# Will this change to a Trainium2 kernel pass its check?

The kernel runs 3 model parts in a row (fastc, vitl, phimoe) on the 8 cores of one Trainium2 chip. It is written with Tile and Bass and kept as a source tree under src/, which a build step joins into one file. The check builds it, runs it in the instruction-level simulator with the race detector on, and compares the outputs with a reference. The source before the change passes.

## The change

~~~diff
--- a/src/common/consts.py
+++ b/src/common/consts.py
@@ -8,20 +8,20 @@
         self.pick = at("pick", [128, 4, WIDE], BF16)
         self.half = at("half", [128, 8], F32)
         self.tops = at("tops", [128, 4, 128], BF16)
-    def make(self, m):
+    def make(self, m, done):
         g, pool = m.nc.gpsimd, m.pool
         pool.wait(pool.did(g.memset(self.ident[:, :], 0.0)))
         first = pool.did(g.affine_select(out=self.ident[:, :], in_=self.ident[:, :], compare_op=ALU.not_equal, fill=1.0, base=0,
                                          pattern=[[-1, 128]], channel_multiplier=1))
-        pool.did(g.memset(self.half[:, :], -0.5))
-        pool.did(g.memset(self.tops[:, :, :], 0.0))
+        done.at(first, self.ident)
+        done.at(pool.did(g.memset(self.half[:, :], -0.5)), self.half)
         pool.wait(pool.did(g.memset(self.pick[:, :, :], 0.0)))
-        pool.did(g.affine_select(out=self.pick[:, :, :], in_=self.pick[:, :, :], compare_op=ALU.not_equal, fill=1.0, base=0,
-                                 pattern=[[-32, 4], [0, WIDE]], channel_multiplier=1))
+        done.at(pool.did(g.affine_select(out=self.pick[:, :, :], in_=self.pick[:, :, :], compare_op=ALU.not_equal, fill=1.0, base=0,
+                                         pattern=[[-32, 4], [0, WIDE]], channel_multiplier=1)), self.pick)
         pool.wait(first)
-        pool.did(g.tensor_scalar(self.minus[:, :], self.ident[:, :], -1.0, None, ALU.mult))
-    def all(self):
-        return [self.ident, self.minus, self.pick, self.half, self.tops]
+        done.at(pool.did(g.tensor_scalar(self.minus[:, :], self.ident[:, :], -1.0, None, ALU.mult)), self.minus, self.ident)
+    def make_rest(self, m, done):
+        done.at(m.pool.did(m.nc.gpsimd.memset(self.tops[:, :, :], 0.0)), self.tops)
 def add_row(m, out, rows, j, n, first=True, last=False):
     return m.nc.tensor.matmul(out, lhsT=m.const.pick[:, j, 0:n], rhs=rows, start=first, stop=last)
 
--- a/src/fastc/start.py
+++ b/src/fastc/start.py
@@ -47,20 +47,21 @@
         load_first(m, f, done)
         load_rest(m, f, done, stream)
     with section(m, "constants") as done:
-        f.norm.clear(m)
-        m.const.make(m)
-        for t in (*(x[:, :] for x in f.norm.xn), f.mix_got[:, :, :]):
-            m.pool.did(nc.gpsimd.memset(t, 0.0))
-        done.pool = [*m.const.all(), f.norm.mv, f.mix_got]
+        cleared = f.norm.clear(m)
+        m.const.make(m, done)
         for x in f.norm.xn:
-            done.at(m.pool.now(), x)
+            done.at(pool.did(nc.gpsimd.memset(x[:, :], 0.0)), x)
+        m.const.make_rest(m, done)
+        done.at(pool.did(nc.gpsimd.memset(f.mix_got[:, :, :], 0.0)), f.mix_got)
+        done.at(cleared, f.norm.mv)
     with section(m, "first_norm") as done:
-        keep_warm(m, 11)
+        act.did(nc.scalar.activation(out=f.rinv[:, 0:1], in_=m.const.half[0:ROWS, 0:1], func=ACT.Silu))
+        done.at(f.early.turn(m, 5), f.early.cols, m.arena.pairs[2])
+        keep_warm(m, 8)
         pe.did(nc.tensor.matmul(m.arena.bank(0)[:, 0:128], lhsT=m.const.ident[:, :], rhs=m.const.ident[:, :], start=True, stop=True))
-        act.did(nc.scalar.activation(out=f.rinv[:, 0:1], in_=m.const.half[0:ROWS, 0:1], func=ACT.Silu))
         for g, t in enumerate(f.norm.norm_both(m, [lambda g=g: (f.xin[:, g, :], None) for g in range(GROUPS)], EPS)):
             done.at(t, f.norm.xn[g])
-        done.pe = [m.const.ident, m.const.pick, m.arena.pairs[0]]
+        done.pe = [f.early.rows, m.const.ident, m.const.pick, m.arena.pairs[0], m.arena.pairs[2]]
         done.act = [m.const.half, f.rinv]
         done.dve = [f.xin, *f.norm.own()]
         done.pool = [m.const.half, f.norm.mv, f.norm.rstd]
@@ -68,12 +69,10 @@
     def __init__(self, m, f):
         self.m, self.f = m, f
     def before(self):
-        m, f = self.m, self.f
-        ticks = [c.turn(m, bank, scaled) for c, bank, scaled in ((f.early, 5, ()), (f.taps, 4, (("taps", 0, 36, 0.5),)))]
-        m.act.wait(ticks[0])
-        m.dve.wait(ticks[1])
+        pass
     def emit(self):
         m, f, nc, dve = self.m, self.f, self.m.nc, self.m.dve
+        dve.wait(f.taps.turn(m, 4, (("taps", 0, 36, 0.5),)))
         for k in range(4):
             for j in range(TAPS):
                 dve.did(nc.vector.tensor_scalar(f.diag[:, k, j, :], m.const.ident[:, :], f.taps("taps", 4 * j + k), None, ALU.mult))
@@ -108,7 +107,7 @@
         act.did(nc.scalar.copy(out=f.trigT[:, :, :].rearrange("p j t -> p (j t)"), in_=m.arena.bank16(1)[:, 0 : 2 * OWN]))
     def last(self, done):
         f, m = self.f, self.m
-        done.pe += [f.early.rows, f.taps.rows, f.late.rows, f.trig]
+        done.pe += [f.taps.rows, f.late.rows, f.trig]
         done.at(self.wqk, f.wqk, f.wq, f.wk)
         done.act += [f.trig, f.angles, f.late.cols, f.trigT, m.arena.pairs[0]]
         done.at(self.made, f.diag, f.taps.cols, m.const.ident, m.const.minus, f.rot, f.qT, f.kT, f.V)
--- a/src/schedule.py
+++ b/src/schedule.py
@@ -24,7 +24,7 @@
 from src.vitl.state import Vitl
 def fastc(m, f, v, h, stream):
     start(m, f, stream)
-    ffn(m, f, f.xin, "f1", f.f1up, f.f1down, Meanwhile(m, f), then_norm(m, f, EPS), 3)
+    ffn(m, f, f.xin, "f1", f.f1up, f.f1down, Meanwhile(m, f), then_norm(m, f, EPS), 5)
     with opened(m, [f.qT[0:64, :], f.kT[0:64, :]], 2) as cc:
         queries_keys(m, f)
         cc.send(*to_heads(f))
~~~

## Review

The change reorders constant making, moves column turning and raises the last argument of the first ffn call from 3 to 5. It leaves open what section, done.at and the tick objects do. Which lines under src/ define section, at, did, now, wait, turn, own and clear?

~~~text
$ grep -rnE 'def (section|hold|at|did|now|wait|turn|own|clear|norm_both|keep_warm|ffn|then_norm|bank|bank16|load|make)\b' src
src/vitl/state.py:48:    def load(self, m, done):
src/common/warm.py:8:def keep_warm(m, n, bank=0):
src/common/arena.py:10:    def at(self, name, shape, dtype):
src/common/arena.py:22:    def bank(self, i):
src/common/arena.py:24:    def bank16(self, i):
src/common/engines.py:5:    def did(self, ins):
src/common/engines.py:9:    def wait(self, *ticks):
src/common/engines.py:17:    def now(self):
src/common/engines.py:22:    def at(self, tick, *tensors):
src/common/engines.py:26:def section(m, name):
src/common/stream.py:4:def hold(m, tensors):
src/common/stream.py:20:    def load(self, name, slot, tensor, moves):
src/common/consts.py:11:    def make(self, m):
src/common/columns.py:13:    def load(self, m, done, queue, more=()):
src/common/columns.py:19:    def turn(self, m, bank, scaled=(), line=None):
src/common/norms.py:11:    def clear(self, m):
src/common/norms.py:30:    def norm_both(self, m, made, eps):
src/common/norms.py:38:    def own(self):
src/phimoe/state.py:53:    def load(self, m, done):
src/build.py:158:def load(name):
src/fastc/ffn.py:21:def ffn(m, f, x, tag, up, down, meanwhile, tail, warm, now=(0, 1)):
src/fastc/ffn.py:60:def then_norm(m, f, eps):
~~~

The grep placed section, did, wait, now and at in src/common/engines.py, and turn in src/common/columns.py. How does did number ticks, what does wait emit, and how does section publish the per-tensor ticks given by at?

~~~text
$ cat -n src/common/engines.py | sed -n '1,60p'
1	from contextlib import contextmanager
2	class Line:
3	    def __init__(self, sem, engine):
4	        self.engine, self.sem, self.n, self.seen = engine, sem, 0, {}
5	    def did(self, ins):
6	        ins.then_inc(self.sem, 1)
7	        self.n += 1
8	        return self, self.n
9	    def wait(self, *ticks):
10	        for tick in ticks:
11	            if tick is None:
12	                continue
13	            line, n = tick
14	            if self.seen.get(line, 0) < n:
15	                self.engine.wait_ge(line.sem, n)
16	                self.seen[line] = n
17	    def now(self):
18	        return self, self.n
19	class Done:
20	    def __init__(self):
21	        self.pe, self.act, self.dve, self.pool, self.more = [], [], [], [], {}
22	    def at(self, tick, *tensors):
23	        line, n = tick
24	        self.more.setdefault((line.sem, n), []).extend(tensors)
25	@contextmanager
26	def section(m, name):
27	    lines = {"pe": m.pe, "act": m.act, "dve": m.dve, "pool": m.pool}
28	    for line in lines.values():
29	        line.n, line.seen = 0, {}
30	    done, table = Done(), {}
31	    with m.tc.tile_critical(name=name, done=table):
32	        yield done
33	        for key, line in lines.items():
34	            tensors = getattr(done, key)
35	            assert line.n > 0 or not tensors, (name, key)
36	            if line.n:
37	                table.setdefault((line.sem, line.n), []).extend(whole(t) for t in tensors)
38	        for key, tensors in done.more.items():
39	            table.setdefault(key, []).extend(whole(t) for t in tensors)
40	def whole(t):
41	    return t[(slice(None),) * len(t.shape)]
42	class Banks:
43	    def __init__(self, m, banks):
44	        self.m, self.banks, self.turn, self.free = m, banks, 0, {}
45	    def take(self):
46	        b = self.banks[self.turn % len(self.banks)]
47	        self.turn += 1
48	        self.m.pe.wait(self.free.get(b))
49	        return b
50	    def give(self, b, tick):
51	        self.free[b] = tick
~~~

The lines show that section zeroes each Line count, opens m.tc.tile_critical with a table keyed by semaphore and count, and adds every at entry to it. What does clear in src/common/norms.py return, and what does norm_both wait for?

~~~text
$ cat -n src/common/norms.py | sed -n '1,80p'
1	from src.common.names import ACT, ALU, BF16, F32
2	class Norm:
3	    def __init__(self, m, name, rows, groups, width, first=0):
4	        self.rows, self.groups, self.width, self.p = rows, groups, width, slice(first, first + rows)
5	        self.parts = max(1, width // 512)
6	        at = m.arena.at
7	        self.stats = at(name + "_stats", [128, groups, self.parts, 6], F32)
8	        self.mv = at(name + "_mv", [128, groups, 2], F32)
9	        self.rstd = at(name + "_rstd", [128, groups], F32)
10	        self.xn = [at(f"{name}_xn{g}", [128, width], BF16) for g in range(groups)]
11	    def clear(self, m):
12	        return m.pool.did(m.nc.gpsimd.memset(self.mv[:, :, :], 1.0))
13	    def part(self, m, g, c, x, ready):
14	        m.dve.wait(ready)
15	        self.last = m.dve.did(m.nc.vector.bn_stats(out=self.stats[self.p, g, c, :], in_=x))
16	    def measure(self, m, g, eps):
17	        nc, dve, pool, p = m.nc, m.dve, m.pool, self.p
18	        dve.wait(self.last)
19	        dve.wait(dve.did(nc.vector.bn_aggr(out=self.mv[p, g, :], in_=self.stats[p, g, :, :])))
20	        pool.wait(dve.did(nc.vector.tensor_scalar(self.mv[p, g, 1:2], self.mv[p, g, 1:2], eps, None, ALU.add)))
21	        return pool.did(nc.gpsimd.tensor_tensor(self.rstd[:, g : g + 1], self.mv[:, g, 1:2], m.const.half[:, 0:1], ALU.pow))
22	    def rows_of(self, g):
23	        return self.mv[self.p, g, 0:1], self.rstd[self.p, g : g + 1]
24	    def apply(self, m, g, x, eps, root=None):
25	        m.dve.wait(root or self.measure(m, g, eps))
26	        return m.dve.did(m.nc.vector.tensor_scalar(self.xn[g][self.p, :], x, *self.rows_of(g), ALU.subtract, ALU.mult))
27	    def norm(self, m, g, x, eps, ready):
28	        self.part(m, g, 0, x, ready)
29	        return self.apply(m, g, x, eps)
30	    def norm_both(self, m, made, eps):
31	        x0, t = made[0]()
32	        self.part(m, 0, 0, x0, t)
33	        root = self.measure(m, 0, eps)
34	        x1, t1 = made[1]()
35	        first = self.apply(m, 0, x0, eps, root)
36	        self.part(m, 1, 0, x1, t1)
37	        return [first, self.apply(m, 1, x1, eps)]
38	    def own(self):
39	        return [self.stats, self.mv, self.rstd]
40	def in_turn(tiles, alone=False):
41	    half = tiles // 2
42	    return list(range(tiles)) if alone else [k for j in range(half) for k in (half + j, j)]
43	class Turner:
44	    def __init__(self, m, done, home, rows, p=None):
45	        self.m, self.done, self.home, self.rows, self.p, self.free = m, done, home, rows, p or slice(0, 128), [None, None]
46	        self.pitch = self.p.stop - self.p.start
47	    def flip(self, src, tiles, xn=None):
48	        m, half, ticks = self.m, tiles // 2, []
49	        for i in range(2):
50	            m.pe.wait(xn, self.free[i])
51	            for j in range(half):
52	                to = m.arena.bank16(6 + i)[:, j * self.pitch : (j + 1) * self.pitch]
53	                t = m.nc.tensor.transpose(to, src(i * half + j), m.const.ident[self.p, self.p])
54	            ticks.append(m.pe.did(t))
55	        self.flipped = ticks
56	        return ticks
57	    def _bank(self, i, half):
58	        return self.m.arena.bank16(6 + i)[:, 0 : half * self.pitch].rearrange("p (k t) -> p k t", t=self.pitch)
59	    def plain(self, out, tiles, cols=None):
60	        m, half, ticks, cols = self.m, tiles // 2, [], cols or slice(0, self.rows)
61	        for i, line in enumerate((m.act, m.dve)):
62	            line.wait(self.flipped[i])
63	            src, dst = self._bank(i, half)[:, :, cols], out[:, i * half : (i + 1) * half, :]
64	            self.free[i] = line.did(m.nc.scalar.copy(out=dst, in_=src) if i == 0 else m.nc.vector.tensor_copy(out=dst, in_=src))
65	            ticks += [self.free[i]] * half
66	            self.done.at(self.free[i], m.arena.pairs[3], self.home)
67	        return ticks
68	    def scaled(self, out, tiles, gain, bias, func=ACT.Identity, alone=False):
69	        m, half, ticks = self.m, tiles // 2, []
70	        for i in range(2):
71	            by_act = i == 0 or alone or func != ACT.Identity
72	            line = m.act if by_act else m.dve
73	            line.wait(self.flipped[i])
74	            for j in range(half):
75	                k, src = i * half + j, self._bank(i, half)[:, j, 0 : self.rows]
76	                if by_act:
77	                    t = m.nc.scalar.activation(out=out[:, k, :], in_=src, func=func, scale=gain(k), bias=bias(k))
78	                else:
79	                    t = m.nc.vector.tensor_scalar(out[:, k, :], src, gain(k), bias(k), ALU.mult, ALU.add)
80	                ticks.append(line.did(t))
~~~

The lines show that clear returns the tick of the mv memset, and that norm_both runs DVE and pool steps ordered by ticks. What does turn in src/common/columns.py issue, which engine copies by default, which bank does it use, and what tick does it return?

~~~text
$ cat -n src/common/columns.py | sed -n '1,60p'
1	from src.common.names import BF16, F32
2	class Columns:
3	    def __init__(self, m, name, vectors, spare=0):
4	        self.at, rows = {}, 0
5	        for key, v in vectors:
6	            self.at[key] = rows
7	            rows += v.shape[0] // 128
8	        rows += spare
9	        assert rows <= 128
10	        self.name, self.vectors, self.n = name, vectors, rows
11	        self.rows = m.arena.at(name + "_rows", [128, 128], BF16)
12	        self.cols = m.arena.at(name + "_cols", [128, rows], F32)
13	    def load(self, m, done, queue, more=()):
14	        moves = [(self.rows[self.at[k] : self.at[k] + v.shape[0] // 128, :], v.rearrange("(k p) -> k p", p=128)) for k, v in self.vectors]
15	        sem = m.tc.alloc_semaphore("in_" + self.name)
16	        for out, src in [*moves, *more]:
17	            queue.dma_start(out=out, in_=src).then_inc(sem, 16)
18	        done.more[(sem, 16 * (len(moves) + len(more)))] = [self.rows]
19	    def turn(self, m, bank, scaled=(), line=None):
20	        out = m.arena.bank16(bank)[:, 0 : self.n]
21	        t = m.pe.did(m.nc.tensor.transpose(out, self.rows[0 : self.n, :], m.const.ident[0 : self.n, 0 : self.n]))
22	        if line is m.act:
23	            m.act.wait(t)
24	            return m.act.did(m.nc.scalar.copy(out=self.cols[:, :], in_=out))
25	        m.dve.wait(t)
26	        t = m.dve.did(m.nc.vector.tensor_copy(out=self.cols[:, :], in_=out))
27	        for key, k, n, factor in scaled:
28	            m.dve.wait(t)
29	            c = self.cols[:, self.at[key] + k : self.at[key] + k + n]
30	            t = m.dve.did(m.nc.vector.tensor_scalar(c, c, factor, None, m.alu.mult))
31	        return t
32	    def __call__(self, key, k=0):
33	        c = self.at[key] + k
34	        return self.cols[:, c : c + 1]
~~~

The lines show that turn transposes rows on PE into a given 16-bit bank, copies on DVE by default, and returns the last DVE tick. How does src/common/arena.py map bank, bank16 and pairs, and to which pair does bank 5 belong?

~~~text
$ cat -n src/common/arena.py | sed -n '1,60p'
1	from src.common.memory import FIXED_AT, PLAN, RING_AT, SLAB, SLOT, verify
2	from src.common.names import BF16, F32
3	BANK = 512
4	class Arena:
5	    def __init__(self, nc):
6	        self.nc, self.sizes = nc, {}
7	        self.base = (nc.sbuf_base + 31) // 32 * 32
8	        self.slab = nc.alloc_sbuf_tensor("slab", [128, SLAB // 4], F32)
9	        self.pairs = [nc.alloc_psum_tensor(f"banks{2 * i}{2 * i + 1}", [128, 2, BANK], F32) for i in range(4)]
10	    def at(self, name, shape, dtype):
11	        size = 4 if dtype == F32 else 2
12	        for n in shape[1:]:
13	            size *= n
14	        self.sizes[name] = size
15	        return self.nc.alloc_sbuf_tensor_at(name, shape, dtype, offset=self.base + PLAN[name][0])
16	    def on(self, name, shape, dtype, offset):
17	        assert RING_AT <= offset < FIXED_AT + SLOT
18	        return self.nc.alloc_sbuf_tensor_at(name, shape, dtype, offset=self.base + offset)
19	    def check(self):
20	        assert self.sizes.keys() == PLAN.keys(), self.sizes.keys() ^ PLAN.keys()
21	        verify(self.sizes)
22	    def bank(self, i):
23	        return self.pairs[i // 2][:, i % 2, :]
24	    def bank16(self, i):
25	        return self.bank(i).bitcast(BF16)
~~~

The lines show that bank 5 is half of pairs[2], and that tiles lie at fixed offsets in PLAN. Which banks, column reads and waits does ffn in src/fastc/ffn.py use, and where does it call before and emit?

~~~text
$ cat -n src/fastc/ffn.py | sed -n '1,80p'
1	from src.common.consts import add_row
2	from src.common.engines import Banks, section
3	from src.common.names import ACT, ALU
4	from src.common.norms import Turner, in_turn
5	from src.common.warm import keep_warm
6	from src.fastc.config import GROUPS, HIDDEN, ROWS
7	def add_bias(m, out, rows, r, n):
8	    return m.nc.tensor.matmul(out, lhsT=rows[:, :], rhs=m.const.ident[:, r : r + 1].to_broadcast([128, n]), start=False, stop=True)
9	def up_tiles(m, f, up, tag, hT, banks):
10	    nc, pe, act, ticks = m.nc, m.pe, m.act, []
11	    for t in range(16):
12	        b, w, c = banks.take(), up[t * len(up) // 16], t * 128 % (HIDDEN // len(up))
13	        ps = m.arena.bank(b)[:, 0 : GROUPS * ROWS].rearrange("p (g t) -> p g t", g=GROUPS)
14	        for i, k in enumerate(in_turn(4)):
15	            pe.wait(hT[0][k], hT[1][k])
16	            last = nc.tensor.matmul(ps, lhsT=w[:, k, c : c + 128], rhs=f.hT[:, :, k, :], start=i == 0, stop=i == 3)
17	        act.wait(pe.did(last))
18	        ticks.append(act.did(nc.scalar.activation(out=f.hid[:, :, t, :], in_=ps, func=ACT.Silu, bias=f.cols(f"b_{tag}up", t))))
19	        banks.give(b, ticks[t])
20	    return ticks
21	def ffn(m, f, x, tag, up, down, meanwhile, tail, warm, now=(0, 1)):
22	    nc, pe, act, s = m.nc, m.pe, m.act, f.norm
23	    rows, columns = 16 // len(down), f.early if tag == "f1" else f.late
24	    row, at = f.row("b_" + tag + "down")
25	    with section(m, "ffn_" + tag) as done:
26	        meanwhile.before()
27	        turner, hT = Turner(m, done, f.hT, ROWS), []
28	        for g in range(GROUPS):
29	            turner.flip(lambda k: s.xn[g][:, 128 * k : 128 * k + 128], 4)
30	            done.at(pe.now(), s.xn[g])
31	            keep_warm(m, 3 if g else warm, 3)
32	            hT.append(turner.scaled(f.hT[:, g, :, :], 4, lambda k: f.cols("g_" + tag, k), lambda k: f.cols("b_" + tag, k), alone=g == 0))
33	        meanwhile.emit()
34	        hid = up_tiles(m, f, up, tag, hT, Banks(m, (0, 1, 2, 3)))
35	        meanwhile.later(hid[1])
36	        done.at(pe.now(), f.hT, m.arena.pairs[0], m.arena.pairs[1])
37	        done.at(act.now(), m.arena.pairs[0], m.arena.pairs[1])
38	        for g in range(GROUPS):
39	            ps = m.arena.bank(4 + g)[0:ROWS, :]
40	            add_row(m, ps, row, at, ROWS)
41	            for k in range(16):
42	                pe.wait(hid[k])
43	                last = nc.tensor.matmul(ps, lhsT=f.hid[:, g, k, :], rhs=down[k // rows][:, k % rows, :], start=False, stop=k == 15)
44	            made = pe.did(last)
45	            if g in now:
46	                join(m, f, done, x, g, made, tail)
47	            if g == 0:
48	                meanwhile.between()
49	        meanwhile.end()
50	        done.pe += [*up, *down, f.rows, m.const.ident, m.const.pick, f.hid, m.arena.pairs[2]]
51	        done.act += [columns.cols, f.hid]
52	        done.dve += [f.x, *s.own(), columns.cols]
53	        done.pool += [s.rstd, s.mv, m.const.half]
54	        meanwhile.last(done)
55	def join(m, f, done, x, g, made, tail):
56	    m.dve.wait(made)
57	    t = m.dve.did(m.nc.vector.scalar_tensor_tensor(f.x[:, g, :], m.arena.bank(4 + g)[0:ROWS, :], 0.5, x[:, g, :], ALU.mult, ALU.add))
58	    done.at(t, m.arena.pairs[2], x.tensor if hasattr(x, "tensor") else x)
59	    tail(done, g, t)
60	def then_norm(m, f, eps):
61	    def tail(done, g, tick):
62	        done.at(f.norm.norm(m, g, f.x[:, g, :], eps, tick), f.norm.xn[g])
63	    return tail
~~~

The lines show the hazards: bank 4 is copied by DVE in emit() and then overwritten by add_row at line 40 on PE, whose DVE waits through hT come from ticks before emit(). Other points to check are early.cols read on ACT without before(), the memory of early.cols, and repeated table entries for const.ident. Which pages describe when the race detector reports a read and a later write on another engine?

~~~text
$ grep -rnE 'race (detect|condition|check)|data race|[Rr]ace detector|detect_race|RaceDetect|write.after.read' docs
(library or docs, not printed)
~~~

The grep answered: docs/trainium-docs/memories/02-psum.md line 206 says that the simulator's race detector reports unordered accesses of two engines to one PSUM bank and quadrant, whatever their bytes; that leaves bank 4 exposed if PE learns no later DVE tick. Next hazard is memory, since the change writes early.cols in first_norm: where does PLAN in src/common/memory.py place it, and do other entries alive at start cover that byte or the bytes behind it?

~~~text
$ cat -n src/common/memory.py | sed -n '1,60p'
1	STAGES = ("start", "ffn1", "heads", "attend", "conv", "ffn2", "out",
2	          "enter", "vattend", "keys", "project", "mlp",
3	          "pattend", "leave")
4	SLAB = 212_000
5	RING_AT, SLOT, RING = 61_440, 16_384, 8
6	FIXED_AT = RING_AT + RING * SLOT
7	PLAN = {
8	    "ident": (0, "start", "leave"),
9	    "minus": (256, "start", "keys"),
10	    "pick": (512, "start", "project"),
11	    "half": (1856, "start", "pattend"),
12	    "fc_early_rows": (2048, "start", "ffn1"),
13	    "fc_taps_rows": (3072, "start", "ffn1"),
14	    "fc_rows": (2432, "start", "heads"),
15	    "fc_bias_rows": (4096, "start", "ffn2"),
16	    "fc_angles": (9216, "start", "ffn1"),
17	    "fc_mix_got": (16000, "start", "conv"),
18	    "fc_n_stats": (18048, "start", "out"),
19	    "fc_n_mv": (18112, "start", "out"),
20	    "fc_n_rstd": (18144, "start", "out"),
21	    "fc_n_xn0": (18176, "start", "out"),
22	    "fc_n_xn1": (19200, "start", "out"),
23	    "fc_mask": (32704, "start", "conv"),
24	    "fc_xin": (32768, "start", "ffn1"),
25	    "fc_rinv": (60896, "start", "attend"),
26	    "tops": (210976, "start", "vattend"),
27	    "fc_early_cols": (2304, "ffn1", "ffn1"),
28	    "fc_cols": (2688, "ffn1", "ffn2"),
29	    "fc_taps_cols": (3328, "ffn1", "ffn1"),
30	    "fc_trig": (8192, "ffn1", "ffn1"),
31	    "fc_x": (9856, "ffn1", "out"),
32	    "fc_hT": (20224, "ffn1", "ffn2"),
33	    "fc_diag": (21568, "ffn1", "conv"),
34	    "fc_trigT": (30784, "ffn1", "heads"),
35	    "fc_rot": (31424, "ffn1", "heads"),
36	    "fc_hid": (34816, "ffn1", "ffn1", "ffn2", "ffn2"),
37	    "fc_wqk": (40960, "ffn1", "heads"),
38	    "fc_qT": (53760, "ffn1", "attend"),
39	    "fc_kT": (56352, "ffn1", "attend"),
40	    "fc_V": (58912, "ffn1", "attend"),
41	    "fc_raw": (32768, "heads", "heads"),
42	    "fc_straight": (35328, "heads", "heads"),
43	    "fc_turned": (36608, "heads", "heads"),
44	    "fc_qk": (49152, "heads", "attend"),
45	    "fc_v0": (51712, "heads", "attend"),
46	    "fc_v1": (52736, "heads", "attend"),
47	    "fc_mix_send": (13952, "attend", "conv"),
48	    "fc_PT0": (32768, "attend", "attend"),
49	    "fc_PT1": (36224, "attend", "attend"),
50	    "fc_rest": (60256, "attend", "attend"),
51	    "fc_part": (60768, "attend", "attend"),
52	    "fc_bc_g_out": (6144, "conv", "out"),
53	    "fc_bc_b_out": (7168, "conv", "out"),
54	    "fc_gate": (32768, "conv", "conv"),
55	    "fc_u": (35456, "conv", "conv"),
56	    "vl_c_all0": (51200, "conv", "enter"),
57	    "vl_c_all1": (56320, "conv", "enter"),
58	    "vl_rows": (208896, "conv", "ffn2"),
59	    "vl_bv": (209984, "conv", "out"),
60	    "vl_gb16": (209408, "conv", "out"),
~~~

The lines show fc_early_cols placed at 2304 and declared live for ffn1, while the change writes it in first_norm. Of the start entries, the nearest begin at 2048 and 2432; fc_cols, from ffn1 on, begins at 2688. Next, cross-section cover: where do docs describe tile_critical with a done table and what it orders inside its body?

~~~text
$ grep -rnE 'tile_critical|done=' docs/trainium-docs/programming-models
(library or docs, not printed)
~~~

The grep pointed to docs/trainium-docs/programming-models/02-tile.md lines 118 to 160: Tile adds no waits between the instructions of a section body, values count from entry, and a tile under several keys needs them all. What does the page say at lines 140 to 175 about per-instruction entry waits?

~~~text
$ cat -n docs/trainium-docs/programming-models/02-tile.md | sed -n '140,175p'
(library or docs, not printed)
~~~

Page lines 153 and 169 answer: by line 153, with done=, Tile holds a body instruction back for previous uses of its tensors, and code behind the section until a listed tile that it depends on has reached its value, so early.cols and bank 5 stay covered across sections, while order inside ffn_f1 is left to the kernel. Which waits stand in src/fastc/ffn.py and src/fastc/start.py, and which of them lie between emit() and add_row at line 40 of src/fastc/ffn.py?

~~~text
$ grep -rnE '\.wait\(|\.take\(|\.give\(|add_row\(' src/fastc
src/fastc/start.py:73:        m.act.wait(ticks[0])
src/fastc/start.py:74:        m.dve.wait(ticks[1])
src/fastc/start.py:81:        dve.wait(zero)
src/fastc/start.py:99:        act.wait(f.late.turn(m, 0, line=act))
src/fastc/start.py:102:        pe.wait(self.trig)
src/fastc/start.py:107:        act.wait(pe.did(last))
src/fastc/final.py:12:        dve.wait(f.norm.measure(m, g, EPS))
src/fastc/final.py:14:        dve.wait(dve.did(nc.vector.scalar_tensor_tensor(f.x[:, g, :], f.x[:, g, :], mean, f.bc["g_out"][:, :], ALU.subtract, ALU.mult)))
src/fastc/final.py:24:        m.act.wait(m.pe.did(t))
src/fastc/conv.py:10:        add_row(m, m.arena.bank(4 + g)[0:ROWS, :], *f.row(key), ROWS)
src/fastc/conv.py:14:            pe.wait(ticks[k])
src/fastc/conv.py:18:        dve.wait(made[g])
src/fastc/conv.py:31:        b = [gates.take(), values.take()]
src/fastc/conv.py:37:                pe.wait(hT[0][k], hT[1][k])
src/fastc/conv.py:41:                act.wait(ready)
src/fastc/conv.py:43:                gates.give(b[0], gate)
src/fastc/conv.py:44:        dve.wait(ready, gate)
src/fastc/conv.py:46:        values.give(b[1], made)
src/fastc/conv.py:47:    dve.wait(made)
src/fastc/conv.py:72:        pe.wait(made, zero)
src/fastc/conv.py:89:        pe.wait(xn[1])
src/fastc/ffn.py:12:        b, w, c = banks.take(), up[t * len(up) // 16], t * 128 % (HIDDEN // len(up))
src/fastc/ffn.py:15:            pe.wait(hT[0][k], hT[1][k])
src/fastc/ffn.py:17:        act.wait(pe.did(last))
src/fastc/ffn.py:19:        banks.give(b, ticks[t])
src/fastc/ffn.py:40:            add_row(m, ps, row, at, ROWS)
src/fastc/ffn.py:42:                pe.wait(hid[k])
src/fastc/ffn.py:56:    m.dve.wait(made)
src/fastc/attend.py:36:        m.pe.wait(rest, zero)
src/fastc/qkv.py:16:            pe.wait(raw_in.get((g - 1, i)))
src/fastc/qkv.py:20:                    pe.wait(hT[k])
src/fastc/qkv.py:23:            act.wait(pe.did(last), rot_in.get((g - 1, i)))
src/fastc/qkv.py:27:            pe.wait(raw_in[g, i], rot_in.get((g - 1, i)))
src/fastc/qkv.py:31:            dve.wait(raw_in[g, i])
src/fastc/qkv.py:33:            dve.wait(turned)
src/fastc/qkv.py:35:            dve.wait(straight, rot_in[g, i])
src/fastc/qkv.py:54:            add_row(m, ps, *f.row("b_v"), HALF)
src/fastc/qkv.py:57:            act.wait(pe.did(last))
~~~

The grep lists the waits of src/fastc: between the taps copy and add_row at ffn.py line 40, the waits that the kernel writes for PE are those at lines 12 and 15 there, and ACT at line 17 waits for PE. None of them names a DVE tick after the copy. Does the detector stop the changed kernel on bank 4?

## Verdict

1. The change turns early in first_norm (bank 5), and turns taps (bank 4) in emit() instead of before().
2. Bank 4 before: the DVE taps copies (columns.py 26-30) preceded the DVE half of scaled. PE waited for hT[1] (ffn.py 15), whose second half is on DVE (norms.py 72, 79), so PE knew the copy was finished before add_row (ffn.py 40).
3. Bank 4 now: emit() (ffn.py 33) follows scaled (line 32), so the DVE copy comes after every DVE tick in hT. Until add_row, PE otherwise waits for bank ticks from ACT (ffn.py 12, 18-19); ACT waits for PE (17). The PE wait for hid (42) stands behind add_row and names ACT ticks too. Nothing orders the copy's read with add_row's write.
4. Tile adds no waits between instructions of a section body (02-tile.md 118, 169), and 02-psum.md 206 says unordered accesses of two engines to one bank and quadrant are reported. This weighs most: it should fire, although the copy likely ends early in time.
5. Bank 5 and early.cols: the done entry for early.cols and pairs[2] lets Tile make the accesses of ffn_f1 to them wait for first_norm's ticks (02-tile.md 153). Closed.
6. Memory: 2304 lies between start entries 2048 and 2432 (memory.py 12, 14, 27). Closed for early_cols.
7. Constants: a tile under several keys needs all of them (02-tile.md 147), and clear returns its tick (norms.py 12). Closed.

Forecast: data race.

## The check

~~~text
tile_stack_fastc_vitl_phimoe.py: 39 modules, 1866 lines
E   concourse.bass_interp.WorkerRaceCondition: Worker process crashed during simulation: 1 (exit code 1), 2 (exit code 1), 3 (exit code 1), 4 (exit code 1), 5 (exit code 1), 6 (exit code 1), 7 (exit code 1), 8 (exit code 1)
E   Worker 1 raised bass_rust.PsumBankConflict: PSUM bank conflict (core 0): PE WRITE(banks45) and the earlier DVE READ(banks45) both use PSUM bank 4, partitions 0-31, and nothing orders them: the earlier instruction is DVE instruction #15 and engine PE is only synchronized with DVE instructions through #14. Two engines may not access one 2048-byte PSUM bank within the same 32-partition quadrant at the same time, reads included and whether or not their bytes overlap (here partitions 0-127 on DVE and 0-83 on PE): the bank is one single-ported RAM per partition and the hardware does not arbitrate. On trn2 the NEFF runs to completion and NRT reports TRAINIUM_NC_ERROR_TYPE_PSUM_COLLISION (NRT_EXEC_COMPLETED_WITH_ERR, code 1004), a colliding read can return corrupted data and a colliding Activation or DVE write is mostly dropped; measured for every pairing of a PE write, an Activation read or write and a DVE read or write in one block, clean across quadrants and across banks. Order the two with a semaphore wait, or put them on different banks. (neuron-cc's scheduler fences such pairs, in 
E   Prior Instruction I-442 : DVE TensorCopy wait:S[did_pe]>=2 out=[dt.float32@timed_kernel/fc_taps_cols_108_set:[[36, 128], [1, 36]]] in=[dt.bfloat16@banks45_set:[[2048, 128], [1, 36]]]  update:S[did_dve]++1 layer=timed_kernel
E   Current Instruction I-608 :  PE Matmult wait:S[in_rows]>=96 out=[dt.float32@banks45_set:[[1024, 84], [1, 512]]] in=[dt.bfloat16@timed_kernel/fc_bias_rows_109_set:[[1024, 128], [1, 512]], dt.bfloat16@timed_kernel/pick_96_set:[[672, 128], [1, 84]]] start_tensor_calc=True stop_tensor_calc=False tile_size=(128, 128) tile_position=(0, 0)  layer=timed_kernel
E   Prior READ AP: PhysicalAccessPattern(ap=[[2048, 128], [1, 36]], offset=0, dtype=dt.bfloat16, dynamic_ap_info=None, memref='banks45', memsetref='banks45_set', shape_register=None, bass_ap=None)
E   Current WRITE AP: PhysicalAccessPattern(ap=[[1024, 84], [1, 512]], offset=0, dtype=dt.float32, dynamic_ap_info=None, memref='banks45', memsetref='banks45_set', shape_register=None, bass_ap=None)
E   Prior Instruction Traceback:
E     File "test_sim_stack_fastc_vitl_phimoe.py", line 1161, in test_tile_stack_fastc_vitl_phimoe
E       _rtest()
E     File "test_sim_stack_fastc_vitl_phimoe.py", line 867, in test_tile_stack_fastc_vitl_phimoe
E       _ret = tile_stack_fastc_vitl_phimoe_kernel(tc, ins, outs)
E     File "src/main.py:12, in tile_stack_fastc_vitl_phimoe_kernel
E       schedule__run(common_machine__Machine(tc, ins, outs))
E     File "src/schedule.py:102, in schedule__run
E       schedule__fastc(m, f, v, h, stream)
E     File "src/schedule.py:27, in schedule__fastc
E       fastc_ffn__ffn(m, f, f.xin, "f1", f.f1up, f.f1down, fastc_start__Meanwhile(m, f), fastc_ffn__then_norm(m, f, fastc_config__EPS), 5)
E     File "src/fastc/ffn.py:33, in fastc_ffn__ffn
E       meanwhile.emit()
E     File "src/fastc/start.py:75, in emit
E       dve.wait(f.taps.turn(m, 4, (("taps", 0, 36, 0.5),)))
E     File "src/common/columns.py:26, in turn
E       t = m.dve.did(m.nc.vector.tensor_copy(out=self.cols[:, :], in_=out))
E   Current Instruction Traceback:
E     File "test_sim_stack_fastc_vitl_phimoe.py", line 1161, in test_tile_stack_fastc_vitl_phimoe
E       _rtest()
E     File "test_sim_stack_fastc_vitl_phimoe.py", line 867, in test_tile_stack_fastc_vitl_phimoe
E       _ret = tile_stack_fastc_vitl_phimoe_kernel(tc, ins, outs)
E     File "src/main.py:12, in tile_stack_fastc_vitl_phimoe_kernel
E       schedule__run(common_machine__Machine(tc, ins, outs))
E     File "src/schedule.py:102, in schedule__run
E       schedule__fastc(m, f, v, h, stream)
E     File "src/schedule.py:27, in schedule__fastc
E       fastc_ffn__ffn(m, f, f.xin, "f1", f.f1up, f.f1down, fastc_start__Meanwhile(m, f), fastc_ffn__then_norm(m, f, fastc_config__EPS), 5)
E     File "src/fastc/ffn.py:40, in fastc_ffn__ffn
E       common_consts__add_row(m, ps, row, at, fastc_config__ROWS)
E     File "src/common/consts.py:26, in common_consts__add_row
E       return m.nc.tensor.matmul(out, lhsT=m.const.pick[:, j, 0:n], rhs=rows, start=first, stop=last)
E   (The other workers' errors are in this exception's `raised`, and on stderr.)
1 failed
~~~

## Finding the cause

The run reported PsumBankConflict on bank 4 between the taps copy at columns.py line 26 and add_row at ffn.py line 40, with PE synchronized through DVE #14 and the copy being #15. Does a PE wait for the taps tick in later(), after up_tiles, let the check pass?

The message names a PE Matmult write to bank 4 (ffn.py line 40, add_row) and the earlier DVE TensorCopy read of bank 4 (columns.py line 26, the taps turn at start.py line 75). PE is synchronized with DVE through instruction 14, and the copy is instruction 15. In before() the copy preceded the DVE half of scaled, so the PE waits for hT[1] at ffn.py line 15 covered it. The change moved the turn into emit(), which ffn.py line 33 calls after scaled, so the copy follows the last hT tick. Apart from the hT waits at line 15, the PE waits that the kernel writes between emit() and add_row name ACT ticks. The wait for hid[k] at line 42 comes after add_row, and it names ACT as well.

~~~diff
--- a/src/fastc/start.py
+++ b/src/fastc/start.py
@@ -72,7 +72,8 @@
         pass
     def emit(self):
         m, f, nc, dve = self.m, self.f, self.m.nc, self.m.dve
-        dve.wait(f.taps.turn(m, 4, (("taps", 0, 36, 0.5),)))
+        self.turned = f.taps.turn(m, 4, (("taps", 0, 36, 0.5),))
+        dve.wait(self.turned)
         for k in range(4):
             for j in range(TAPS):
                 dve.did(nc.vector.tensor_scalar(f.diag[:, k, j, :], m.const.ident[:, :], f.taps("taps", 4 * j + k), None, ALU.mult))
@@ -85,6 +86,7 @@
             dve.did(nc.vector.tensor_copy(out=f.rot[a + 32 : a + 64, a : a + 32], in_=m.const.minus[a + 32 : a + 64, a + 32 : a + 64]))
         self.made = dve.now()
     def later(self, tick):
+        self.m.pe.wait(self.turned)
         m, f, nc, act = self.m, self.f, self.m.nc, self.m.act
         for j in range(2):
             for g in range(2):
~~~

The check likely passes. PE then waits, behind the up matmuls and ahead of add_row, for the DVE tick of the scaled taps, which follows the bank 4 copy. No cycle is expected, because the transpose that the copy needs stands earlier on PE.

~~~text
tile_stack_fastc_vitl_phimoe.py: 39 modules, 1868 lines
Relative error of output 0 in the simulator: 3.694e-03
Relative error of output 1 in the simulator: 4.543e-03
Relative error of output 2 in the simulator: 5.692e-03
1 passed
~~~

The fix was run again with one part left out at a time (lines of the changed kernel):
- src/fastc/start.py:75: needed; without it: E   AttributeError: 'fastc_start__Meanwhile' object has no attribute 'turned'
- src/fastc/start.py:88: needed; without it: E   concourse.bass_interp.WorkerRaceCondition: Worker process crashed during simulation: 1 (exit code 1), 2 (exit code 1), 3 (exit code 1), 4 (exit code 1), 5 (exit code 1), 6 (exit code 1), 7 (exit c

## Why

The change moved the taps turn from before() to emit(), which src/fastc/ffn.py calls at line 33, after the scaled calls. The DVE copy that reads bank 4 (src/common/columns.py line 26) thus came after the DVE ticks in hT that PE waits for at ffn.py line 15. PE then wrote bank 4 in add_row (line 40) with nothing ordering the two: the run raised PsumBankConflict, with PE synchronized through DVE instruction 14 and the copy being 15. With a PE wait for self.turned in later() the check passed; leaving that wait out raised WorkerRaceCondition again. In the source before the change and in the version that passed, PE waited, before add_row, for a DVE tick that followed the bank 4 copy; in the failing version its last DVE wait before add_row named an earlier one.

Read before the verdict: src/common/engines.py:1-60, src/common/norms.py:1-80, src/common/columns.py:1-60, src/common/arena.py:1-60, src/fastc/ffn.py:1-80, src/common/memory.py:1-60, docs/trainium-docs/programming-models/02-tile.md:140-175.
